# Will this change to a Trainium2 kernel pass its check?

The kernel runs 3 model parts in a row (bertl, mixerl, mpt1b) on the 8 cores of one Trainium2 chip. It is written with Tile and Bass and kept as a source tree under src/, which a build step joins into one file. The check builds it, runs it in the instruction-level simulator with the race detector on, and compares the outputs with a reference. The source before the change passes.

## The change

~~~diff
--- a/src/bertl/loads.py
+++ b/src/bertl/loads.py
@@ -10,9 +10,9 @@
     a, ins, load, act = k.a, k.ins, k.stream.load, k.nc.scalar
     vectors(k, "vecs0", VECS, act)
     for j in range(2 * BLOCK):
-        load(a[f"x{j}"], [(a[f"x{j}"][:], ins["bertl_x"][j * 128 : (j + 1) * 128, :])], act if j == 1 else None)
-        if j in (1, 2, 4):
-            n = {1: "q", 2: "k", 4: "v"}[j]
+        load(a[f"x{j}"], [(a[f"x{j}"][:], ins["bertl_x"][j * 128 : (j + 1) * 128, :])], act if j == 3 else None)
+        if j in (0, 1, 3):
+            n = {0: "q", 1: "k", 3: "v"}[j]
             load(a["w" + n], [(a["w" + n][:], ins["bertl_w_" + n][:, :].rearrange("(p k) m -> p k m", k=8))], act)
     load(a["bv"], [(a["bv"][:], ins["bertl_b_v"][:].unsqueeze(0).broadcast_to([128, 128]))], act)
 def own_rows(k):
--- a/src/mixerl/tokens.py
+++ b/src/mixerl/tokens.py
@@ -3,13 +3,16 @@
 from src.common.section import Section
 from src.mixerl.config import COL, EPS, TILES
 def norm(k):
-    a = k.a
+    a, v = k.a, k.nc.vector
     x, ln = a["y0A"], a["ln4"]
     with Section(k, "token_norm") as s:
         marks = [norms.half_stats(k, ln, n, x[:, n * 512 : (n + 1) * 512]) for n in range(2)]
         mean, r, m = norms.rstd(k, ln, 96, EPS, *marks)
-        m = norms.affine(k, s.dve, a["h"][:], a["t"][:96], x[:], mean, r, a["r_gt"][:], a["r_bt"][:], m)
-        s.ends(m, x, ln, a["h"], a["t"], a["r_gt"], a["r_bt"])
+        m = norms.center(k, s.dve, a["h"][:], x[:], mean, r, m)
+        for row, op in (("r_gt", ALU.mult), ("r_bt", ALU.add)):
+            s.dve.wait(m)
+            m = s.dve.mark(v.tensor_tensor(out=a["h"][:], in0=a["h"][:], in1=a[row][:], op=op))
+        s.ends(m, x, ln, a["h"], a["r_gt"], a["r_bt"])
 def up(k):
     nc, a = k.nc, k.a
     with Section(k, "mix_up") as s:
--- a/src/mpt1b/plan.py
+++ b/src/mpt1b/plan.py
@@ -14,6 +14,5 @@
 for _i in range(8):
     PLAN[f"prp{_i}"] = (100864 + 1024 * _i, (128, 512), BF, 5, 5)
     PLAN[f"ppart{_i}"] = (109056 + 1024 * _i, (128, 512), BF, 5, 5)
-for _i in range(2):
-    PLAN[f"y2_{_i}"] = (67584 + 4096 * _i, (16, 2048), BF, 5, 5)
+    PLAN[f"y2_{_i}"] = (67584 + 1024 * _i, (16, 512), BF, 5, 5)
 
--- a/src/mpt1b/rows.py
+++ b/src/mpt1b/rows.py
@@ -47,7 +47,7 @@
         full = s.pe.mark(nc.tensor.matmul(bank, lhsT=a["s16"][:], rhs=a[f"prp{i}"][:], start=False, stop=True))
         line = s.dve if i % 2 else s.act
         line.wait(full)
-        e = line.mark((nc.vector.tensor_copy if i % 2 else nc.scalar.copy)(out=a[f"y2_{g}"][:, 512 * n : 512 * n + 512], in_=bank))
+        e = line.mark((nc.vector.tensor_copy if i % 2 else nc.scalar.copy)(out=a[f"y2_{i}"][:], in_=bank))
         s.ends(full, a["ident"], a["y1"], a["s16"], a[f"prp{i}"])
-        s.ends(e, a[f"y2_{g}"], a.pairs[2 + i % 4 // 2])
+        s.ends(e, a[f"y2_{i}"], a.pairs[2 + i % 4 // 2])
 
--- a/src/schedule.py
+++ b/src/schedule.py
@@ -72,7 +72,8 @@
             link.gather(a[f"allxA{c}"][:], a["x1TA"][:, c], "R p k t -> S p R k t", hold=c == 0)
 def second_link(k):
     a = k.a
-    with Link(k, "tokens", 9, [a["allxB"][:], *(a[f"rp{j}"][:] for j in range(6)), a["ht"][:], a["ot"][:]]) as link:
+    outs = [a[n][:] for n in ("allxB", *(f"rp{j}" for j in range(6)), "ht", "ot")]
+    with Link(k, "tokens", 10, [*outs, k.every[0][0:768, :]]) as link:
         rows.norm_b(k)
         mpt1b_loads.up(k)
         for m in range(4):
@@ -93,6 +94,7 @@
         up(k, "wu", "allxB", "hidB", 1, "bertl")
         rows.add_up(k, "A", [5])
         rows.second_norm(k, "A")
+        rows_out(k, link, 0, 0, 6, a["y0A"][:])
         tokens.norm(k)
         link.scatter(a["ht"][:], a["h"][:], "R (j q) (S c) -> S (R q) j c", S=8, q=16)
         for m in range(2, 4):
@@ -111,7 +113,7 @@
 def third_link(k):
     a = k.a
     outs = [a[n][:] for n in ("alln0", "alln1", *(f"mrp{j}" for j in range(6)), *(f"rp{j}" for j in range(6, 10)))]
-    with Link(k, "channels", 13, [*outs, k.every[0][0:768, :]]) as link:
+    with Link(k, "channels", 12, outs) as link:
         channels.flip(k)
         for c in range(2):
             link.gather(a[f"alln{c}"][:], a["n1T"][:, c], "R p k t -> S p R k t", hold=True)
@@ -119,7 +121,6 @@
         warm(k, 16, 0)
         for j in range(6, 10):
             send_part(k, link, f"rp{j}", f"part{j}")
-        rows_out(k, link, 0, 0, 6, a["y0A"][:])
         mpt1b_loads.down(k)
         folds = iter(range(16))
         for m in range(4):
@@ -167,13 +168,13 @@
 def finish_piece(k, link, i):
     g, n = PIECES[i]
     mpt1b_rows.finish(k, i)
-    dst, _ = y2_rows(k, g, slice(512 * n, 512 * n + 512))
-    home.send(k, link, lambda r: dst[:, r], k.a[f"y2_{g}"][:, 512 * n : 512 * n + 512])
-    if n >= 2:
-        cols = slice(0, 1536) if n == 2 else slice(1536, 2048)
-        src, out = y2_rows(k, g, cols)
-        with k.tc.If(k.pid == 0):
+    dst, out = y2_rows(k, g, slice(512 * n, 512 * n + 512))
+    home.send(k, link, lambda r: dst[:, r], k.a[f"y2_{i}"][:])
+    with k.tc.If(k.pid == 0):
+        for j in range(2):
+            k.nc.sync.dma_start(out=out[j, 0], in_=k.a[f"y2_{i}"][8 * j : 8 * j + 8, :])
+        if n >= 2:
+            src, out = y2_rows(k, g, slice(0, 1536) if n == 2 else slice(1536, 2048))
             for j in range(2):
-                k.nc.sync.dma_start(out=out[j, 0], in_=k.a[f"y2_{g}"][8 * j : 8 * j + 8, cols])
                 k.nc.sync.dma_start(out=out[j, 1:], in_=src[j, 1:])
 
~~~

## Review

The change touches load queues, the token norm, y2 tile placement, and moves output rows from the third link to the second. Where does the helper of the moved rows_out call stand, and how does the second link open?

~~~text
$ cat -n src/schedule.py | sed -n '1,80p'
1	from src.bertl import rows
2	from src.bertl.attention import attention
3	from src.bertl import config as bertl
4	from src.bertl import loads as bertl_loads
5	from src.bertl import plan as bertl_plan
6	from src.common import consts, home, mlp, plan, stream
7	from src.common.arena import Arena, plan_of
8	from src.common.ctx import BF, Ctx
9	from src.common.exchange import Link
10	from src.common.section import Sems
11	from src.common.warm import warm
12	from src.mixerl import channels, tokens
13	from src.mixerl import config as mixerl
14	from src.mixerl import loads as mixerl_loads
15	from src.mixerl import plan as mixerl_plan
16	from src.mpt1b import loads as mpt1b_loads
17	from src.mpt1b import plan as mpt1b_plan
18	from src.mpt1b import rows as mpt1b_rows
19	from src.mpt1b.config import LAG, PIECES
20	def run(tc, ins, outs):
21	    k = Ctx(tc, ins, outs)
22	    k.a = Arena(tc.nc, plan_of([plan.PLAN, bertl_plan.PLAN, mixerl_plan.PLAN, mpt1b_plan.PLAN]))
23	    k.sems, k.stream = Sems(tc), stream.Stream(k)
24	    k.every = [tc.nc.dram_tensor(f"every{i}", list(o.shape), BF) for i, o in enumerate(outs)]
25	    with tc.manual_schedule():
26	        tc.nc.scalar.preload_act_table_set("natural_log_exp_and_others")
27	        bertl_loads.head(k)
28	        consts.matrices(k)
29	        k.pid = tc.nc.sync.partition_id()
30	        bertl_loads.own_rows(k)
31	        k.stream.use(stream.BODY)
32	        bertl_loads.rest(k)
33	        bertl_loads.vectors(k, "vecs1", mixerl.VECS)
34	        mixerl_loads.weights(k)
35	        first_link(k)
36	        second_link(k)
37	        third_link(k)
38	        fourth_link(k)
39	def up(k, w, x, hid, m, layer):
40	    k.stream.drip()
41	    cols, col = ("cols0", bertl.COL["b_up"]) if layer == "bertl" else ("cols1", mixerl.COL["b_c0up"])
42	    mlp.up(k, k.a[w], k.a[x], k.a[hid], m, k.a[cols], col)
43	def down(k, w, hid, j, part):
44	    k.stream.drip()
45	    mlp.down(k, k.a[w], k.a[hid], j, k.a[part])
46	def send_part(k, link, dst, src):
47	    link.scatter(k.a[dst][:], k.a[src][:], "R (S q) n -> S (R q) n", S=8)
48	def rows_out(k, link, i, first, last, src):
49	    dst, out = (t[128 * first : 128 * last, :].rearrange("(j r q) c -> j r q c", r=8, q=16) for t in (k.every[i], k.outs[i]))
50	    home.send(k, link, lambda r: dst[:, r], src)
51	    with k.tc.If(k.pid == 0):
52	        for j in range(last - first):
53	            k.nc.sync.dma_start(out=out[j, 0], in_=src[16 * j : 16 * j + 16, :])
54	def copy_out(k, i, j):
55	    rows_ = slice(128 * j + 16, 128 * j + 128)
56	    with k.tc.If(k.pid == 0):
57	        k.nc.sync.dma_start(out=k.outs[i][rows_, :], in_=k.every[i][rows_, :])
58	def first_link(k):
59	    a = k.a
60	    with Link(k, "attention", 4, [a[n][:] for n in ("recvA", "recvB", "allxA0", "allxA1")]) as link:
61	        rows.residual(k)
62	        rows.biases(k)
63	        attention(k)
64	        link.scatter(a["recvA"][:], a["mixA"][:], "R p S t -> S p R t")
65	        k.nc.scalar.preload_act_table_set("gelu_apprx_tanh_and_others")
66	        link.scatter(a["recvB"][:], a["mixB"][:], "R p S t -> S p R t")
67	        warm(k, 8, 0)
68	        rows.first(k)
69	        consts.columns(k, "vecs1", "cols1", 0)
70	        warm(k, 24, 0)
71	        for c in range(2):
72	            link.gather(a[f"allxA{c}"][:], a["x1TA"][:, c], "R p k t -> S p R k t", hold=c == 0)
73	def second_link(k):
74	    a = k.a
75	    with Link(k, "tokens", 9, [a["allxB"][:], *(a[f"rp{j}"][:] for j in range(6)), a["ht"][:], a["ot"][:]]) as link:
76	        rows.norm_b(k)
77	        mpt1b_loads.up(k)
78	        for m in range(4):
79	            up(k, "wu", "allxA0", "hidA0", m, "bertl")
80	        rows.flip_b(k)
~~~

Those lines show rows_out issuing home.send and then core 0 copies on the sync queue, and Link taking a count of 9 for the second link. What does the number in src/common/exchange.py count, and which waits does the Link class place on transfers?

~~~text
$ cat -n src/common/exchange.py | sed -n '1,23p'
1	from src.common import layout
2	class Link:
3	    def __init__(self, k, name, sends, outs):
4	        self.k, self.name, self.n = k, name, 0
5	        self.guard = k.tc.collective(replica_groups=layout.GROUPS, shared_outs=outs, sems=sends)
6	    def __enter__(self):
7	        self.cc = self.guard.__enter__()
8	        self.k.link = self
9	        return self
10	    def __exit__(self, *exc):
11	        assert exc[0] or self.n == len(self.cc.sems), (self.name, self.n)
12	        return self.guard.__exit__(*exc)
13	    def take(self):
14	        self.n += 1
15	        return self.cc.sems[self.n - 1]
16	    def _send(self, out, in_, hold, **word):
17	        sem = self.take()
18	        inc = self.cc.remote_dma_broadcast_einops(out, in_, remote_sem=sem, **word)
19	        self.cc.wait_inc(sem, inc, acquire=[out], block_collective=hold)
20	    def scatter(self, out, in_, pattern, hold=False, **sizes):
21	        self._send(out, in_, hold, rearrange=pattern, sizes=sizes or None)
22	    def gather(self, out, in_, pattern, hold=False, **sizes):
23	        self._send(out, in_, hold, repeat=pattern, sizes=sizes or None)
~~~

Link asserts on exit that its takes equal the declared sends, and each wait acquires the output tile. Line 50 of src/schedule.py hands its transfers to home.send, which prints no order of its own in those lines. How many sends does home.send take from the link, and what does it wait for?

~~~text
$ cat -n src/common/home.py | sed -n '1,15p'
1	from concourse import mybir
2	from concourse.replica_groups import get_cc_xor_peer_info
3	from src.common.layout import CORES
4	ARMS = 128
5	def send(k, link, dst, src):
6	    sem, total = link.take(), 0
7	    for arm in k.tc.SwitchCoreId([mybir.EngineType.Pool], n=ARMS):
8	        rank = arm.logical % CORES
9	        if rank:
10	            peer = get_cc_xor_peer_info(arm.logical, rank)
11	            link.cc.remote_dma(dst(rank), src, remote_sem=sem, pid=peer.peer_pid, routing_id=peer.peer_routing_id, dma_engine_mask=peer.peer_dma_mask)
12	        else:
13	            total = sum(bin(get_cc_xor_peer_info(arm.logical, r).peer_dma_mask).count("1") for r in range(1, CORES))
14	            link.cc.wait_inc(sem, total, acquire=[dst(r) for r in range(1, CORES)])
15	    return total
~~~

The second link puts the token norm ahead of the scatter of h. Which tiles, engines and end marks does the token section use, in particular t and h?

~~~text
$ cat -n src/mixerl/tokens.py | sed -n '1,41p'
1	from src.common import norms
2	from src.common.ctx import ACT, ALU
3	from src.common.section import Section
4	from src.mixerl.config import COL, EPS, TILES
5	def norm(k):
6	    a = k.a
7	    x, ln = a["y0A"], a["ln4"]
8	    with Section(k, "token_norm") as s:
9	        marks = [norms.half_stats(k, ln, n, x[:, n * 512 : (n + 1) * 512]) for n in range(2)]
10	        mean, r, m = norms.rstd(k, ln, 96, EPS, *marks)
11	        m = norms.affine(k, s.dve, a["h"][:], a["t"][:96], x[:], mean, r, a["r_gt"][:], a["r_bt"][:], m)
12	        s.ends(m, x, ln, a["h"], a["t"], a["r_gt"], a["r_bt"])
13	def up(k):
14	    nc, a = k.nc, k.a
15	    with Section(k, "mix_up") as s:
16	        for m in range(4):
17	            bank = a.bank(4 + m)[:, :128]
18	            for j in range(TILES):
19	                mm = nc.tensor.matmul(bank, lhsT=a["wtu"][:, j, m * 128 : (m + 1) * 128], rhs=a["ht"][:, j, :], start=j == 0, stop=j == TILES - 1)
20	            full = s.pe.mark(mm)
21	            s.act.wait(full)
22	            e = s.act.mark(nc.scalar.activation(out=a["h1"][:, m, :], in_=bank, func=ACT.Gelu_apprx_tanh, bias=a["cols1"][:, COL["b_tu0"] + m : COL["b_tu0"] + m + 1]))
23	        s.ends(full, a["wtu"], a["ht"])
24	        s.ends(e, a["h1"], a["cols1"], a.pairs[2], a.pairs[3])
25	def down(k):
26	    nc, a = k.nc, k.a
27	    with Section(k, "mix_down") as s:
28	        for half in range(2):
29	            bank = a.bank(4 + half)
30	            for j in range(3):
31	                t = (3 * half + j) * 128
32	                for i in range(4):
33	                    mm = nc.tensor.matmul(bank[:, j * 128 : (j + 1) * 128], lhsT=a["wtd"][:, i, t : t + 128], rhs=a["h1"][:, i, :], start=i == 0, stop=i == 3)
34	            full = s.pe.mark(mm)
35	            s.dve.wait(full)
36	            c = COL["b_td0"] + 3 * half
37	            bias = a["cols1"][:, c : c + 3].unsqueeze(2).broadcast_to([128, 3, 128])
38	            src = bank[:, :384].rearrange("p (j c) -> p j c", j=3)
39	            e = s.dve.mark(nc.vector.tensor_tensor(out=a["o2"][:, 3 * half : 3 * half + 3, :], in0=src, in1=bias, op=ALU.add))
40	        s.ends(full, a["wtd"], a["h1"])
41	        s.ends(e, a["o2"], a["cols1"], a.pairs[2])
~~~

The change replaces norms.affine by norms.center and a hand-written loop, and drops t from the ends call of the token section. What do affine and center write in src/common/norms.py, and which marks and waits does each use?

~~~text
$ cat -n src/common/norms.py | sed -n '1,27p'
1	from src.common.ctx import ALU, I32
2	GUESS = float(0x5F3759DF - (1 << 22))
3	STEPS = (-1.50088, -1.5000006)
4	def half_stats(k, ln, h, src, *after):
5	    s = k.s
6	    s.dve.wait(*after)
7	    return s.dve.mark(k.nc.vector.bn_stats(out=ln[: src.shape[0], 6 * h : 6 * h + 6], in_=src))
8	def rstd(k, ln, rows, eps, *after):
9	    s, v = k.s, k.nc.vector
10	    mean, var, half, t, y = (ln[:rows, i : i + 1] for i in range(12, 17))
11	    s.dve.wait(*after)
12	    s.dve.wait(s.dve.mark(v.bn_aggr(out=ln[:rows, 12:14], in_=ln[:rows, 0:12].rearrange("p (c s) -> p c s", s=6))))
13	    s.dve.wait(s.dve.mark(v.tensor_scalar(out=half, in0=var, scalar1=0.5, scalar2=eps / 2, op0=ALU.mult, op1=ALU.add)))
14	    m = s.dve.mark(v.tensor_scalar(out=y.bitcast(I32), in0=half.bitcast(I32), scalar1=-0.5, scalar2=GUESS, op0=ALU.mult, op1=ALU.add))
15	    for step in STEPS:
16	        s.dve.wait(m)
17	        s.dve.wait(s.dve.mark(v.tensor_scalar(out=t, in0=y, scalar1=y, scalar2=half, op0=ALU.mult, op1=ALU.mult)))
18	        m = s.dve.mark(v.scalar_tensor_tensor(out=y, in0=t, scalar=step, in1=y, op0=ALU.add, op1=ALU.mult))
19	    return mean, y, m
20	def center(k, line, out, src, mean, r, *after):
21	    line.wait(*after)
22	    return line.mark(line.eng.tensor_scalar(out=out, in0=src, scalar1=mean, scalar2=r, op0=ALU.subtract, op1=ALU.mult))
23	def affine(k, line, out, t, src, mean, r, gain, bias, *after):
24	    line.wait(*after)
25	    m = line.mark(line.eng.scalar_tensor_tensor(out=t, in0=src, scalar=mean, in1=gain, op0=ALU.subtract, op1=ALU.mult))
26	    line.wait(m)
27	    return line.mark(line.eng.scalar_tensor_tensor(out=out, in0=t, scalar=r, in1=bias, op0=ALU.mult, op1=ALU.add))
~~~

The plan entries for y2 carry an offset, a shape and two numbers, 5 and 5. What does src/common/arena.py make of these, and which check does it make for overlapping tiles?

~~~text
$ cat -n src/common/arena.py | sed -n '1,37p'
1	from src.common.ctx import BF, F32
2	BASE = 16512
3	SIZE = 212800
4	BYTES = {BF: 2, F32: 4}
5	def plan_of(layers):
6	    plan = {}
7	    for rows in layers:
8	        for name, row in rows.items():
9	            assert name not in plan, name
10	            plan[name] = row
11	    return plan
12	def check(plan):
13	    spans = []
14	    for name, (off, shape, dt, first, last) in plan.items():
15	        size = BYTES[dt]
16	        for n in shape[1:]:
17	            size *= n
18	        assert off % 32 == 0 and off + size <= SIZE, (name, off, size)
19	        spans.append((off, off + size, first, last, name))
20	    spans.sort()
21	    for i, (lo, hi, first, last, name) in enumerate(spans):
22	        for lo2, hi2, first2, last2, name2 in spans[i + 1 :]:
23	            if lo2 >= hi:
24	                break
25	            assert last < first2 or last2 < first, f"{name} [{lo}, {hi}) and {name2} [{lo2}, {hi2}) share bytes in one phase"
26	class Arena:
27	    def __init__(self, nc, plan):
28	        check(plan)
29	        self.nc, self.plan, self.placed = nc, plan, {}
30	        self.pairs = [nc.alloc_psum_tensor(f"pair{i}", [128, 2, 512], F32) for i in range(4)]
31	    def __getitem__(self, name):
32	        if name not in self.placed:
33	            off, shape, dt, _, _ = self.plan[name]
34	            self.placed[name] = self.nc.alloc_sbuf_tensor_at(name, list(shape), dt, offset=BASE + off)
35	        return self.placed[name]
36	    def bank(self, i):
37	        return self.pairs[i // 2][:, i % 2, :]
~~~

Arena refuses tiles that share bytes in one phase, and the moved y2 tiles keep 8 times 1024 bytes from 67584, the same end as 2 times 4096. The load change moves the act queue from x1 to x3 and shifts the weights earlier. How does src/common/stream.py order loads between the sync and act queues, and which semaphores does it count?

~~~text
$ cat -n src/common/stream.py | sed -n '1,52p'
1	HEAD, BODY, DRIP = 12, 4, 2
2	class Stream:
3	    def __init__(self, k):
4	        self.k, self.n, self.ring, self.waiting = k, 0, None, []
5	        self.rings = {n: [k.tc.alloc_semaphore(f"load{n}_{i}") for i in range(n)] for n in (HEAD, BODY, DRIP)}
6	        self.turns = dict.fromkeys(self.rings, 0)
7	        self.gate_sem, self.gates = k.tc.alloc_semaphore("gate"), 0
8	        self.use(HEAD)
9	    def use(self, ring):
10	        self.ring = ring
11	    def _next(self, ring, n=1):
12	        at = self.turns[ring]
13	        self.turns[ring] += n
14	        return [(at + i) % ring for i in range(n)]
15	    def load(self, tensor, parts, queue=None):
16	        k = self.k
17	        sem = self.rings[self.ring][self._next(self.ring)[0]]
18	        self.n += 1
19	        with k.tc.tile_critical(name=f"load{self.n}", done={(sem, 16 * len(parts)): [tensor[:]]}):
20	            for out, src in parts:
21	                (queue or k.nc.sync).dma_start(out=out, in_=src).then_inc(sem, 16)
22	    def _pieces(self, tensor, src, c0):
23	        kt, m = tensor.shape[1], tensor.shape[2]
24	        rows = src[:, c0 : c0 + m].rearrange("(k p) m -> p k m", p=128)
25	        step = max(1, 1024 // m)
26	        return [(tensor[:, i : i + step, :], rows[:, i : i + step, :]) for i in range(0, kt, step)]
27	    def weight(self, tensor, src, c0=0):
28	        k, ring, pieces = self.k, self.rings[self.ring], self._pieces(tensor, src, c0)
29	        counts, done = [0] * len(ring), {}
30	        self.n += 1
31	        with k.tc.tile_critical(name=f"load{self.n}", done=done):
32	            for r, (out, rows) in zip(self._next(self.ring, len(pieces)), pieces):
33	                if counts[r]:
34	                    k.nc.sync.wait_ge(ring[r], counts[r])
35	                k.nc.sync.dma_start(out=out, in_=rows).then_inc(ring[r], 16)
36	                counts[r] += 16
37	            done.update({(ring[r], c): [tensor[:]] for r, c in enumerate(counts) if c})
38	    def row(self, tensor, src):
39	        self.load(tensor, [(tensor[:], src[:].unsqueeze(0).broadcast_to(list(tensor.shape)))])
40	    def later(self, tensor, src, c0=0):
41	        self.waiting += [(tensor, *piece) for piece in self._pieces(tensor, src, c0)]
42	    def drip(self, n=1):
43	        k = self.k
44	        for tensor, out, src in self.waiting[:n]:
45	            sem = self.rings[DRIP][self._next(DRIP)[0]]
46	            self.n += 1
47	            self.gates += 1
48	            with k.tc.tile_critical(name=f"load{self.n}", done={(sem, 16): [tensor[:]]}):
49	                k.nc.tensor.nop().then_inc(self.gate_sem, 1)
50	                k.nc.sync.wait_ge(self.gate_sem, self.gates)
51	                k.nc.sync.dma_start(out=out, in_=src).then_inc(sem, 16)
52	        del self.waiting[:n]
~~~

The split y2 tiles need names y2_0 to y2_7 and PIECES of eight pairs. Which lines of src/ give PIECES and LAG, name y2, and place the tiles h, t, y0A, r_gt and r_bt?

~~~text
$ grep -rnE 'PIECES|LAG|y2_|"(h|t|y0A|r_gt|r_bt|ln4)"' src
src/mpt1b/config.py:2:LAG = 3
src/mpt1b/config.py:3:PIECES = [(g, n) for g in range(2) for n in range(4)]
src/mpt1b/rows.py:5:from src.mpt1b.config import EPS, PIECES
src/mpt1b/rows.py:42:    g, n = PIECES[i]
src/mpt1b/rows.py:50:        e = line.mark((nc.vector.tensor_copy if i % 2 else nc.scalar.copy)(out=a[f"y2_{g}"][:, 512 * n : 512 * n + 512], in_=bank))
src/mpt1b/rows.py:52:        s.ends(e, a[f"y2_{g}"], a.pairs[2 + i % 4 // 2])
src/mpt1b/plan.py:18:    PLAN[f"y2_{_i}"] = (67584 + 4096 * _i, (16, 2048), BF, 5, 5)
src/bertl/probs.py:3:LAG = 2
src/bertl/probs.py:48:    for i in range(len(steps) + LAG):
src/bertl/probs.py:51:        if i >= LAG:
src/bertl/probs.py:52:            c, r = steps[i - LAG]
src/bertl/probs.py:53:            add(k, c, r, *made[i - LAG])
src/bertl/rows.py:6:S = {"A": ("s", "t", 0, 3), "B": ("s2", "t2", 1, 2)}
src/bertl/plan.py:20:    "t": (137728, (128, 1024), F32, 1, 3),
src/bertl/plan.py:45:    "y0A": (209408, (96, 1024), BF, 2, 4),
src/schedule.py:19:from src.mpt1b.config import LAG, PIECES
src/schedule.py:97:        link.scatter(a["ht"][:], a["h"][:], "R (j q) (S c) -> S (R q) j c", S=8, q=16)
src/schedule.py:122:        rows_out(k, link, 0, 0, 6, a["y0A"][:])
src/schedule.py:157:        for i, (g, n) in enumerate(PIECES):
src/schedule.py:161:            if i >= LAG:
src/schedule.py:162:                finish_piece(k, link, i - LAG)
src/schedule.py:163:        for i in range(len(PIECES) - LAG, len(PIECES)):
src/schedule.py:165:def y2_rows(k, g, cols):
src/schedule.py:168:    g, n = PIECES[i]
src/schedule.py:170:    dst, _ = y2_rows(k, g, slice(512 * n, 512 * n + 512))
src/schedule.py:171:    home.send(k, link, lambda r: dst[:, r], k.a[f"y2_{g}"][:, 512 * n : 512 * n + 512])
src/schedule.py:174:        src, out = y2_rows(k, g, cols)
src/schedule.py:177:                k.nc.sync.dma_start(out=out[j, 0], in_=k.a[f"y2_{g}"][8 * j : 8 * j + 8, cols])
src/mixerl/tokens.py:7:    x, ln = a["y0A"], a["ln4"]
src/mixerl/tokens.py:11:        m = norms.affine(k, s.dve, a["h"][:], a["t"][:96], x[:], mean, r, a["r_gt"][:], a["r_bt"][:], m)
src/mixerl/tokens.py:12:        s.ends(m, x, ln, a["h"], a["t"], a["r_gt"], a["r_bt"])
src/mixerl/plan.py:7:    "r_gt": (79872, (96, 1024), BF, 0, 4),
src/mixerl/plan.py:8:    "r_bt": (81920, (96, 1024), BF, 0, 4),
src/mixerl/plan.py:13:    "h": (187904, (96, 1024), BF, 3, 3),
src/mixerl/channels.py:14:            m = s.dve.mark(nc.vector.tensor_tensor(out=a["x1m"][:, c], in0=a["ot"][:, c], in1=a["y0A"][:, c], op=ALU.add))
src/mixerl/channels.py:20:        s.ends(m, a["x1m"], a["ot"], a["y0A"], ln, a["n1"])
src/mixerl/loads.py:3:    stream.row(a["r_gt"], ins["mixerl_g_t0"])
src/mixerl/loads.py:4:    stream.row(a["r_bt"], ins["mixerl_b_t0"])
~~~

PIECES has eight pairs and LAG 3; t is an F32 tile and h a BF tile, so the new norm rounds its intermediates. The hazards are link semaphores, load semaphore reuse and h precision. Head loads reuse the ring of 12 semaphores, and the load change swaps the semaphore of each of the three weights with that of the x load that stood just before it. What do the docs pages state on collective waits, shared outputs and critical sections?

~~~text
$ grep -rnE 'shared_outs|tile_critical|block_collective|wait_inc|acquire' docs
(library or docs, not printed)
~~~

Which waits does a section with done make at its entry, and how does it treat a reused semaphore?

~~~text
$ cat -n docs/trainium-docs/programming-models/02-tile.md | sed -n '80,158p'
(library or docs, not printed)
~~~

The moved send reads y0A after second_norm. Which engine line writes y0A in src/bertl/rows.py, under which end mark, and does the section list t as well, since t leaves the token norm's ends?

~~~text
$ cat -n src/bertl/rows.py | sed -n '68,122p'
68	    with Section(k, "flip_b"):
69	        _flip(k, "B", [])
70	def keep(k, g):
71	    a = k.a
72	    rows = GROUPS[g][1]
73	    sn, tn, i, _ = S[g]
74	    mean, r = a[f"ln{i}"][:rows, 12:13], a[f"ln{i}"][:rows, 16:17]
75	    x, t = a[sn][:rows], a[tn][:rows]
76	    with Section(k, "keep" + g) as s:
77	        m = norms.affine(k, s.dve, x, t, x, mean, r, a["r_ga"][:rows], a["r_bab"][:rows])
78	        if g == "A":
79	            s.act.wait(m)
80	            hi = s.act.mark(k.nc.scalar.copy(out=a["hi"][:], in_=x))
81	            s.dve.wait(hi)
82	            m = s.dve.mark(k.nc.vector.tensor_tensor(out=a["lo"][:], in0=x, in1=a["hi"][:], op=ALU.subtract))
83	            s.ends(m, a["hi"], a["lo"])
84	        s.ends(m, a[sn], a[tn], a[f"ln{i}"], a["r_ga"], a["r_bab"])
85	def add_up(k, g, js, residual=False):
86	    nc, a = k.nc, k.a
87	    tiles, rows = GROUPS[g]
88	    pair = SUMS
89	    first = [] if g == "B" else [(a["ident"][:rows, :rows], "hi"), (a["ident"][:rows, :rows], "lo")]
90	    parts = (first if residual else []) + [(a["sel" + g][:, j - tiles[0], :], f"rp{j}") for j in js]
91	    with Section(k, "add_up" + g) as s:
92	        for n in range(2):
93	            c, bank = slice(n * 512, (n + 1) * 512), a.pairs[pair][:rows, n, :]
94	            for lhsT, src in parts:
95	                start = src == ("hi" if g == "A" else f"rp{tiles[0]}")
96	                mm = nc.tensor.matmul(bank, lhsT=lhsT, rhs=a[src][:, c], start=start, stop=src == f"rp{tiles[-1]}")
97	        m = s.pe.mark(mm)
98	        s.ends(m, a.pairs[pair], *(a[src] for _, src in parts))
99	        if js:
100	            s.ends(m, a["sel" + g])
101	        if residual:
102	            s.ends(m, a["ident"])
103	def second_norm(k, g):
104	    nc, a = k.nc, k.a
105	    rows = GROUPS[g][1]
106	    sn, tn, i, _ = S[g]
107	    pair = SUMS
108	    ln = a[f"ln{2 + i}"]
109	    y0 = a["y0" + g]
110	    with Section(k, "second_norm" + g) as s:
111	        marks = []
112	        for n in range(2):
113	            src = a.pairs[pair][:rows, n, :]
114	            if g == "B":
115	                x = a[sn][:rows, n * 512 : (n + 1) * 512]
116	                s.dve.wait(s.dve.mark(nc.vector.tensor_tensor(out=x, in0=src, in1=x, op=ALU.add)))
117	                src = x
118	            marks.append(norms.half_stats(k, ln, n, src))
119	        mean, r, m = norms.rstd(k, ln, rows, EPS, *marks)
120	        src = a.pairs[pair][:rows].rearrange("p n c -> p (n c)") if g == "A" else a[sn][:rows]
121	        m = norms.affine(k, s.dve, y0[:], a[tn][:rows], src, mean, r, a["r_gm"][:rows], a["r_bm"][:rows], m)
122	        s.ends(m, a.pairs[pair], ln, a[tn], y0, a["r_gm"], a["r_bm"], *([a[sn]] if g == "B" else []))
~~~

rows.py line 121 writes y0A on the vector line, ended at line 122. The measure of accuracy for the BF rounding of h remains open. Which lines of src/ use norms.center and norms.affine, and how are n1 and pn placed?

~~~text
$ grep -rnE 'TileContext|collective|tol|slots|norms\.(center|affine)|"n1"|"pn"|"o2"' src
src/mpt1b/rows.py:11:    m = norms.center(k, s.dve, a["pn"][:64], x[:64], mean, r, m)
src/mpt1b/rows.py:12:    s.ends(m, ln, a["pn"])
src/mpt1b/rows.py:21:                mm = nc.tensor.matmul(bank[:, n * 64 : (n + 1) * 64], lhsT=a["pn"][:64, f : f + 128], rhs=a["ident"][:64, :64], start=True, stop=True)
src/mpt1b/rows.py:29:        s.ends(full, a["pn"], a["ident"])
src/mpt1b/plan.py:7:    "pn": (117248, (96, 1024), BF, 5, 5),
src/bertl/rows.py:45:        marks.append(norms.center(k, s.dve, a["nrm" + g][:, c], a[sn][:rows, c], mean, r, m))
src/bertl/rows.py:77:        m = norms.affine(k, s.dve, x, t, x, mean, r, a["r_ga"][:rows], a["r_bab"][:rows])
src/bertl/rows.py:121:        m = norms.affine(k, s.dve, y0[:], a[tn][:rows], src, mean, r, a["r_gm"][:rows], a["r_bm"][:rows], m)
src/schedule.py:106:        link.scatter(a["ot"][:], a["o2"][:], "R (S q) j c -> S (j q) (R c)", S=8, q=16)
src/common/exchange.py:5:        self.guard = k.tc.collective(replica_groups=layout.GROUPS, shared_outs=outs, sems=sends)
src/common/exchange.py:19:        self.cc.wait_inc(sem, inc, acquire=[out], block_collective=hold)
src/mixerl/tokens.py:11:        m = norms.affine(k, s.dve, a["h"][:], a["t"][:96], x[:], mean, r, a["r_gt"][:], a["r_bt"][:], m)
src/mixerl/tokens.py:39:            e = s.dve.mark(nc.vector.tensor_tensor(out=a["o2"][:, 3 * half : 3 * half + 3, :], in0=src, in1=bias, op=ALU.add))
src/mixerl/tokens.py:41:        s.ends(e, a["o2"], a["cols1"], a.pairs[2])
src/mixerl/plan.py:15:    "o2": (190976, (128, 6, 128), BF, 3, 3),
src/mixerl/plan.py:16:    "n1": (196096, (96, 1024), BF, 3, 3),
src/mixerl/channels.py:19:            m = norms.center(k, s.dve, a["n1"][:, c], a["x1m"][:, c], mean, r, m)
src/mixerl/channels.py:20:        s.ends(m, a["x1m"], a["ot"], a["y0A"], ln, a["n1"])
src/mixerl/channels.py:24:        marks = flip_rows(k, a["n1"][:], 96, 3, lambda f: a["n1T"][:, :, f, :], a["cols1"], COL["g_c0"], COL["b_c0"])
src/mixerl/channels.py:27:        s.ends(s.pe.last(), a["n1"], a["ident"])
~~~

src showed center rounding to BF in pn and n1. The numerical tolerance and the size of the slot ring in use were not read. Does the changed kernel pass the check, with those two points weighed as open?

## Verdict

1. The change alters five things: the load order in head, the token norm, the y2 tiles, the timing of the core 0 output copies, and the link of rows_out(0).
2. Loads: stream.py lines 15 to 21 give each load its own done value. For a semaphore listed in done=, 02-tile.md line 157 has an increment wait until the count of the section before is complete, so the new order likely changes timing alone.
3. Token norm: norms.py lines 20 to 22 wait and mark, and the new loop waits on each mark before it rewrites h. All these accesses end at the last mark, and t is no longer accessed there. Rounding to BF now occurs three times in h; pn and n1 already hold center results in BF. The tolerance was not read, so this stays open.
4. y2: eight tiles of 1024 bytes from 67584 end at 75776, as two of 4096 did. Each piece ends its own tile, and core 0 copies rows j,0 per piece. The src copies still follow pieces 0 to 2, then 3.
5. rows_out: second_norm ends y0A (rows.py line 122) before the send, and the output region is declared in the second link. Takes become 10 and 12, matching the declared counts. home.send calls wait_inc without block_collective (home.py line 14). The ring size is open.
6. The risk that weighs most is the rounding of h; it likely stays within tolerance.

Forecast: passes.

## The check

~~~text
tile_stack_bertl_mixerl_mpt1b.py: 33 modules, 1241 lines
Relative error of output 0 in the simulator: 3.111e-03
Relative error of output 1 in the simulator: 4.729e-03
Relative error of output 2 in the simulator: 5.479e-03
1 passed
~~~

## What the pass rests on

The changed kernel passed, with relative errors of 3.111e-03, 4.729e-03 and 5.479e-03, so the rounding of h stayed within tolerance. How do the lines of the changed token norm stand now, and where is the wait between center, multiply and add on h?

~~~text
$ cat -n src/mixerl/tokens.py | sed -n '1,20p'
1	from src.common import norms
2	from src.common.ctx import ACT, ALU
3	from src.common.section import Section
4	from src.mixerl.config import COL, EPS, TILES
5	def norm(k):
6	    a, v = k.a, k.nc.vector
7	    x, ln = a["y0A"], a["ln4"]
8	    with Section(k, "token_norm") as s:
9	        marks = [norms.half_stats(k, ln, n, x[:, n * 512 : (n + 1) * 512]) for n in range(2)]
10	        mean, r, m = norms.rstd(k, ln, 96, EPS, *marks)
11	        m = norms.center(k, s.dve, a["h"][:], x[:], mean, r, m)
12	        for row, op in (("r_gt", ALU.mult), ("r_bt", ALU.add)):
13	            s.dve.wait(m)
14	            m = s.dve.mark(v.tensor_tensor(out=a["h"][:], in0=a["h"][:], in1=a[row][:], op=op))
15	        s.ends(m, x, ln, a["h"], a["r_gt"], a["r_bt"])
16	def up(k):
17	    nc, a = k.nc, k.a
18	    with Section(k, "mix_up") as s:
19	        for m in range(4):
20	            bank = a.bank(4 + m)[:, :128]
~~~

Lines 11 to 15 of src/mixerl/tokens.py show three vector writes of h, the last two in place, ordered by the wait at line 13, with the section's end at the last mark. Does the race detector report a missing order on h when that wait alone is gone?

The wait at line 13 of src/mixerl/tokens.py orders the multiply by r_gt behind center, and the add of r_bt behind the multiply. All three write h on the vector engine, and the last two also read it. By line 118 of 02-tile.md the body of a tile_critical section is raw Bass, and Tile puts no waits of its own among the body's instructions, those of a single engine included. Without the wait, the multiply can read h before the write of center has landed, so the race detector should report a RaceCondition on h.

~~~diff
--- a/src/mixerl/tokens.py
+++ b/src/mixerl/tokens.py
@@ -10,7 +10,6 @@
         mean, r, m = norms.rstd(k, ln, 96, EPS, *marks)
         m = norms.center(k, s.dve, a["h"][:], x[:], mean, r, m)
         for row, op in (("r_gt", ALU.mult), ("r_bt", ALU.add)):
-            s.dve.wait(m)
             m = s.dve.mark(v.tensor_tensor(out=a["h"][:], in0=a["h"][:], in1=a[row][:], op=op))
         s.ends(m, x, ln, a["h"], a["r_gt"], a["r_bt"])
 def up(k):
~~~

A data race is likely: the build should pass, and the race detector should stop the run with a RaceCondition on h between vector instructions of the token_norm section, likely center against the multiply.

~~~text
tile_stack_bertl_mixerl_mpt1b.py: 33 modules, 1240 lines
E   concourse.bass_interp.WorkerRaceCondition: Worker process crashed during simulation: 1 (exit code 1), 2 (exit code 1), 3 (exit code 1), 4 (exit code 1), 5 (exit code 1), 6 (exit code 1), 7 (exit code 1), 8 (exit code 1)
E   Worker 1 raised bass_rust.RaceCondition: Single-core race (core 0)
E   READ(timed_kernel/h_1893) without proper synchronization with prior op WRITE(timed_kernel/h_1893) which is DVE instruction #132, but this READ is only synchronized with DVE instructions through #131.
E   Prior Instruction I-1895 : DVE TensorScalarPtr wait:S[dve_2]>=10 out=[dt.bfloat16@timed_kernel/h_1893_set:[[1024, 96], [1, 1024]]] in=[dt.bfloat16@timed_kernel/y0A_1712_set:[[1024, 96], [1, 1024]], dt.float32@timed_kernel/ln4_1873_set+12:[[24, 96], [1, 1]], dt.float32@timed_kernel/ln4_1873_set+16:[[24, 96], [1, 1]]] op0=AluOpType.subtract reverse0=False op1=AluOpType.mult reverse1=False apply_transpose=False is_tensor_scalar_addr=False is_scalar_tensor_tensor=False is_tensor_tensor_scan=False negate_second_output=False  update:S[dve_2]++1 layer=timed_kernel
E   Current Instruction I-1896 : DVE TensorTensor wait:S[load4_3]>=96 out=[dt.bfloat16@timed_kernel/h_1893_set:[[1024, 96], [1, 1024]]] in=[dt.bfloat16@timed_kernel/h_1893_set:[[1024, 96], [1, 1024]], dt.bfloat16@timed_kernel/r_gt_330_set:[[1024, 96], [1, 1024]]] op=AluOpType.mult  update:S[dve_2]++1 layer=timed_kernel
E   Prior WRITE AP: PhysicalAccessPattern(ap=[[1024, 96], [1, 1024]], offset=0, dtype=dt.bfloat16, dynamic_ap_info=None, memref='timed_kernel/h_1893', memsetref='timed_kernel/h_1893_set', shape_register=None, bass_ap=None)
E   Current READ AP: PhysicalAccessPattern(ap=[[1024, 96], [1, 1024]], offset=0, dtype=dt.bfloat16, dynamic_ap_info=None, memref='timed_kernel/h_1893', memsetref='timed_kernel/h_1893_set', shape_register=None, bass_ap=None)
E   Shadow view of prior WRITE:1132
E   Shadow view of current READ:1132
E   Prior Instruction Traceback:
E     File "test_sim_stack_bertl_mixerl_mpt1b.py", line 1161, in test_tile_stack_bertl_mixerl_mpt1b
E       _rtest()
E     File "test_sim_stack_bertl_mixerl_mpt1b.py", line 867, in test_tile_stack_bertl_mixerl_mpt1b
E       _ret = tile_stack_bertl_mixerl_mpt1b_kernel(tc, ins, outs)
E     File "src/main.py:6, in tile_stack_bertl_mixerl_mpt1b_kernel
E       schedule__run(tc, ins, outs)
E     File "src/schedule.py:36, in schedule__run
E       schedule__second_link(k)
E     File "src/schedule.py:98, in schedule__second_link
E       mixerl_tokens__norm(k)
E     File "src/mixerl/tokens.py:11, in mixerl_tokens__norm
E       m = common_norms__center(k, s.dve, a["h"][:], x[:], mean, r, m)
E     File "src/common/norms.py:22, in common_norms__center
E       return line.mark(line.eng.tensor_scalar(out=out, in0=src, scalar1=mean, scalar2=r, op0=common_ctx__ALU.subtract, op1=common_ctx__ALU.mult))
E   Current Instruction Traceback:
E     File "test_sim_stack_bertl_mixerl_mpt1b.py", line 1161, in test_tile_stack_bertl_mixerl_mpt1b
E       _rtest()
E     File "test_sim_stack_bertl_mixerl_mpt1b.py", line 867, in test_tile_stack_bertl_mixerl_mpt1b
E       _ret = tile_stack_bertl_mixerl_mpt1b_kernel(tc, ins, outs)
E     File "src/main.py:6, in tile_stack_bertl_mixerl_mpt1b_kernel
E       schedule__run(tc, ins, outs)
E     File "src/schedule.py:36, in schedule__run
E       schedule__second_link(k)
E     File "src/schedule.py:98, in schedule__second_link
E       mixerl_tokens__norm(k)
E     File "src/mixerl/tokens.py:13, in mixerl_tokens__norm
E       m = s.dve.mark(v.tensor_tensor(out=a["h"][:], in0=a["h"][:], in1=a[row][:], op=op))
E   caused by RuntimeError: in instruction I-1896: OpDebugInfo(OpDebugInfoData { op_name: None, tensorizer_id: None, filename: Some("tile_stack_bertl_mixerl_mpt1b.py"), lineno: Some(910), bass_funcname: Some("mixerl_tokens__norm"), kernel_name: Some("test_tile_stack_bertl_mixerl_mpt1b:timed_kernel"), 
E   (The other workers' errors are in this exception's `raised`, and on stderr.)
1 failed
~~~

## Why

In src/mixerl/tokens.py the changed token_norm writes h with center, then multiplies it by r_gt and adds r_bt in place, all on the vector engine. The s.dve.wait(m) in the loop puts the multiply behind center's mark and the add behind the multiply's. With it the changed kernel passed. Without it, the race detector reported a RaceCondition on core 0: the multiply read h without proper synchronization with center's write. The add was not tested apart, and the runs do not isolate the load order, the eight y2 tiles or the move of rows_out into the second link; they show that these pass together.

Within token_norm, a vector instruction reading the tile its predecessor had just written held with a wait on that predecessor's mark, and the version without that wait in the loop failed.

Read before the verdict: src/schedule.py:1-80, src/common/exchange.py:1-23, src/common/home.py:1-15, src/mixerl/tokens.py:1-41, src/common/norms.py:1-27, src/common/arena.py:1-37, src/common/stream.py:1-52, docs/trainium-docs/programming-models/02-tile.md:80-158, src/bertl/rows.py:68-122.
